# Will this change to a Trainium2 kernel pass its check?

The kernel runs 3 model parts in a row (gemma1b, dsv2, olmo1) on the 8 cores of one Trainium2 chip. It is written with Tile and Bass and kept as a source tree under src/, which a build step joins into one file. The check builds it, runs it in the instruction-level simulator with the race detector on, and compares the outputs with a reference. The source before the change passes.

## The change

~~~diff
--- a/src/phases/attention.py
+++ b/src/phases/attention.py
@@ -23,7 +23,8 @@
     inputs.load_out(k)
     for k0 in (0, 3, 6):
         inputs.load_up(k, "w_gate", 0, k0, k0 + 3)
-    inputs.load_up(k, "w_up", 0, 0, 3)
+    for k0 in (0, 3):
+        inputs.load_up(k, "w_up", 0, k0, k0 + 3)
 def turn_and_project_keys(k):
     warm(k, 12, 5)
     consts.first_gain(k)
@@ -77,8 +78,7 @@
     attend.turn_probs(k, 0, 4)
     attend.turn_probs(k, 1, 5)
     attend.mix(k, 7)
-    for k0 in (3, 6):
-        inputs.load_up(k, "w_up", 0, k0, k0 + 3, k.m["mix"].read)
+    inputs.load_up(k, "w_up", 0, 6, 9, k.m["mix"].ready)
     inputs.load_up(k, "w_gate", 1, 0, 9)
 def gemma1b_out(k):
     consts.turn_gains(k, 6)
--- a/src/phases/dsv2.py
+++ b/src/phases/dsv2.py
@@ -20,8 +20,9 @@
     lift.scale_keys(k, g, 1, b)
 def stream_for_mlp(k, part):
     if part == 0:
+        inputs.load_up(k, "gate", 0, 4, [k.m["y", 0].ready, k.m["x1", 2], k.m["y_attn"]])
         for k0 in (4, 8):
-            inputs.load_up(k, "gate", k0, k0 + 4, k.m["y", 0])
+            inputs.load_up(k, "gate", k0, k0 + 4, k.m["y", 1].ready)
     elif part == 1:
         for name, k0 in (("gate", 12), ("up", 0), ("up", 4)):
             inputs.load_up(k, name, k0, k0 + 4, k.m["kvT", 0])
--- a/src/phases/mlp.py
+++ b/src/phases/mlp.py
@@ -5,16 +5,15 @@
 UP = ((0, 2), (1, 3))
 def stream_for_dsv2(k):
     done = [k.m["x1", 2], k.m["y_attn"]]
-    inputs.load_up(k, "w_up", 1, 0, 9, k.m["hT", 1].read)
+    inputs.load_up(k, "w_up", 1, 0, 9, k.m["hT", 1].ready)
     d_inputs.load_kv(k, [k.m["mix"], k.m["kr", "q", 1], k.m["xo"]])
-    d_inputs.load_tiles(k, "w_q", 0, 16)
     inputs.load_down(k, 0, 3)
     inputs.load_down(k, 3, 7)
+    d_inputs.load_tiles(k, "w_q", 0, 16)
     d_inputs.load_tiles(k, "w_lift", 0, 4)
     d_inputs.load_tiles(k, "w_o", 0, 16)
     d_inputs.pad(k, done)
     d_inputs.zero_down(k)
-    d_inputs.load_up(k, "gate", 0, 4, done)
 def gemma1b_down(k, g, banks=(0, 1, 2)):
     for c in range(3):
         mlp.down_part(k, g, c, banks[c], c == 1)
@@ -31,21 +30,21 @@
         fold.fold_tile(k, "wq", n)
     fold.fold_lift(k)
     late(0)
+    finish.start(k, 0, 7)
+    late(1)
+    finish.end(k, 0, 4)
     fold.fold_tile(k, "wq", 6)
-    late(1)
+    late(2)
+    finish.send(k, 0, 5)
     fold.fold_tile(k, "wq", 7)
-    late(2)
+    late(3)
+    finish.start(k, 1, 6)
+    late(4)
+    finish.end(k, 1, 7)
     fold.fold_tile(k, "wq", 8)
-    finish.start(k, 0, 7)
-    late(3)
-    finish.end(k, 0, 4)
-    late(4)
-    finish.send(k, 0, 5)
-    finish.start(k, 1, 6)
     late(5)
-    finish.end(k, 1, 7)
+    finish.send(k, 1, 4)
     late(6)
-    finish.send(k, 1, 4)
     act_tables.use(k, "gelu")
     mlp.late_act(k, 2)
     act_tables.use(k, "exp")
~~~

## Review

The change moves some weight loads earlier and others later, swaps waits from read marks to ready marks, and reorders the finish and fold steps. This look opens src/phases/mlp.py to find out how the changed phase stands as a whole: which marks, banks and steps surround the moved lines?

~~~text
$ cat -n src/phases/mlp.py | sed -n '1,75p'
1	from src.common import act_tables
2	from src.dsv2 import fold
3	from src.dsv2 import inputs as d_inputs
4	from src.gemma1b import finish, inputs, mlp
5	UP = ((0, 2), (1, 3))
6	def stream_for_dsv2(k):
7	    done = [k.m["x1", 2], k.m["y_attn"]]
8	    inputs.load_up(k, "w_up", 1, 0, 9, k.m["hT", 1].read)
9	    d_inputs.load_kv(k, [k.m["mix"], k.m["kr", "q", 1], k.m["xo"]])
10	    d_inputs.load_tiles(k, "w_q", 0, 16)
11	    inputs.load_down(k, 0, 3)
12	    inputs.load_down(k, 3, 7)
13	    d_inputs.load_tiles(k, "w_lift", 0, 4)
14	    d_inputs.load_tiles(k, "w_o", 0, 16)
15	    d_inputs.pad(k, done)
16	    d_inputs.zero_down(k)
17	    d_inputs.load_up(k, "gate", 0, 4, done)
18	def gemma1b_down(k, g, banks=(0, 1, 2)):
19	    for c in range(3):
20	        mlp.down_part(k, g, c, banks[c], c == 1)
21	def gemma1b_mlp(k):
22	    up = lambda g, j: mlp.up_tile(k, g, j, UP[j % 2])
23	    late = lambda j: mlp.late_tile(k, 2, j, UP[j % 2])
24	    for n, (g, j) in enumerate([(g, j) for js in (range(4), range(4, 7)) for g in (0, 1) for j in js]):
25	        up(g, j)
26	        for i in {7: (0,), 8: (1, 2), 9: (3, 4), 10: (5,), 11: (6,), 12: (7,), 13: (8,)}.get(n, ()):
27	            fold.fold_tile(k, "wkv", i)
28	    act_tables.use(k, "exp")
29	    for n, bank in enumerate((4, 5, 6, 7, 4, 5)):
30	        mlp.down_part(k, n // 3, n % 3, bank, n % 3 == 1)
31	        fold.fold_tile(k, "wq", n)
32	    fold.fold_lift(k)
33	    late(0)
34	    fold.fold_tile(k, "wq", 6)
35	    late(1)
36	    fold.fold_tile(k, "wq", 7)
37	    late(2)
38	    fold.fold_tile(k, "wq", 8)
39	    finish.start(k, 0, 7)
40	    late(3)
41	    finish.end(k, 0, 4)
42	    late(4)
43	    finish.send(k, 0, 5)
44	    finish.start(k, 1, 6)
45	    late(5)
46	    finish.end(k, 1, 7)
47	    late(6)
48	    finish.send(k, 1, 4)
49	    act_tables.use(k, "gelu")
50	    mlp.late_act(k, 2)
51	    act_tables.use(k, "exp")
~~~

The result showed the old order in src/phases/mlp.py: fold_tile "wq" 6 to 8 and finish calls with PSUM banks 7, 4, 5, 6, 7, 4, all among the late calls on UP banks except the last, finish.send(k, 1, 4), which follows late(6). This look opens src/gemma1b/inputs.py: what does load_up do with its last argument?

~~~text
$ cat -n src/gemma1b/inputs.py | sed -n '1,80p'
1	import numpy as np
2	import concourse.bass as bass
3	from src.common.consts import NEVER, Batch, inline
4	from src.common.stream import tiles
5	from src.gemma1b.config import FF, GROUPS, HIDDEN, KT, PAD, PARTS, WINDOW
6	def masks():
7	    out = []
8	    for p in (0, 1):
9	        gap = np.arange(p, 384, 2)[:, None] - np.arange(384)[None, :]
10	        out.append(np.where((gap >= 0) & (gap < WINDOW), 0.0, NEVER))
11	    return np.stack(out, axis=1)
12	def load_x(k, *tiles_):
13	    x = k.ins["gemma1b_x"].rearrange("(i p) d -> p i d", p=128)
14	    for i in tiles_:
15	        batch = Batch(k, k.act, f"x{i}")
16	        batch.load(k.sb["x_tok"][:, i, :], x[:, i, :])
17	        k.m.setdefault("x", []).append(batch.mark())
18	def _by_row(k, name):
19	    return k.sb[name][:], k.ins[f"gemma1b_{name}"].rearrange("(p k) c -> p k c", k=KT)
20	def load_keys(k):
21	    batch = Batch(k, k.act, "w_k")
22	    batch.load(*_by_row(k, "w_k"))
23	    k.m["w_k"] = batch.mark()
24	def load_qkv(k, name, after=()):
25	    k.m[name] = k.stream.load(*_by_row(k, name), after)
26	def load_tables(k, after):
27	    k.m["cos"] = [k.stream.load(k.sb[name][:], k.ins[f"gemma1b_{name}"].rearrange("(i p) d -> p i d", p=128), after) for name in ("cos", "sin")]
28	def load_out(k):
29	    x, x48 = k.ins["gemma1b_x"], k.sb["x48"]
30	    k.m["x48"] = [k.stream.load(x48[16 * g : 16 * g + 16, :], x[bass.ds(k.sp_pid * 16 + 128 * g, 16), :]) for g in range(GROUPS)]
31	    k.m["w_o"] = k.stream.load(k.sb["w_o"][:], tiles(k.ins["gemma1b_w_o"], 0, 8))
32	def load_up(k, name, part, k0, k1, after=()):
33	    c0, c1 = PARTS[part]
34	    out = k.sb[name][:, FF * k0 : FF * k1].rearrange("p (k c) -> p k c", c=FF)[:, :, c0:c1]
35	    k.m.setdefault((name, part), []).append(k.stream.load(out, tiles(k.ins[f"gemma1b_{name}"], k0, k1)[:, :, c0:c1], after))
36	def load_down(k, k0, k1, after=()):
37	    down, n, full = k.ins["gemma1b_w_down"], HIDDEN[-1][1], min(k1, 6)
38	    if k0 < full:
39	        k.m.setdefault("w_down", []).append(k.stream.load(k.sb["w_down"][:, k0:full, :], tiles(down, k0, full), after))
40	    if k1 == 7:
41	        k.m.setdefault("w_down", []).append(k.stream.load(k.sb["w_down"][0:n, 6, :], down[768:864, :], after))
42	def pad(k):
43	    for name in ("w_gate", "w_up"):
44	        k.m["pad"] = k.pool.done(k.nc.gpsimd.memset(k.sb[name][:, KT * FF : KT * FF + PAD], 0.0))
45	def load_head_gains(k):
46	    batch = Batch(k, k.act, "gemma_gains")
47	    for i, name in enumerate(("g_kn", "g_qn")):
48	        batch.load(k.sb["head_gains"][0:1, 256 * i : 256 * i + 256], k.ins[f"gemma1b_{name}"].rearrange("(a c) -> a c", a=1))
49	    k.m["g_n"] = batch.mark()
50	def load_own(k):
51	    sb, c = k.sb, Batch(k, k.pool, "gemma_own")
52	    own, mask = bass.ds(k.pool_pid % 2, 1), inline(k, "gemma_mask", masks())
53	    for name in ("cos", "sin"):
54	        src, t = k.ins[f"gemma1b_{name}"].rearrange("(i two) d -> i two d", two=2), sb[f"{name}_q"]
55	        c.load(t[:, 0:1, :], src[0:128, own, :])
56	        c.load(t[0:64, 1:2, :], src[128:192, own, :])
57	    c.load(sb["mask"][:, 0:1, 0:256], mask[0:128, own, 0:256])
58	    c.load(sb["mask"][0:64, 1:2, :], mask[128:192, own, :])
59	    k.m["own"] = c.mark()
~~~

load_up at lines 32-35 of src/gemma1b/inputs.py sends columns c0 to c1 of FF-wide blocks to k.stream.load with the last argument as after, into k.sb[name]. This look opens src/common/stream.py: how are loads issued, and which semaphores and queue do they use?

~~~text
$ cat -n src/common/stream.py | sed -n '1,80p'
1	from src.common.lanes import Mark
2	def tiles(dram, k0, k1, p=128):
3	    return dram[p * k0 : p * k1, :].rearrange("(k p) c -> p k c", p=p)
4	class Stream:
5	    def __init__(self, k, depth=16):
6	        self.k, self.depth, self.count = k, depth, 0
7	        self.ring = [k.tc.alloc_semaphore(f"stream{i}") for i in range(depth)]
8	    def load(self, out, in_, after=()):
9	        sp = self.k.sp
10	        sp.wait(after)
11	        turn, slot = divmod(self.count, self.depth)
12	        self.count += 1
13	        if turn:
14	            sp.wait(Mark(self.ring[slot], 16 * turn))
15	        sp.eng.dma_start(out=out, in_=in_).then_inc(self.ring[slot], 16)
16	        return Mark(self.ring[slot], 16 * (turn + 1))
~~~

src/common/stream.py showed a ring of 16 semaphores with waits on SP before a DMA. Several of the changed loads wait for marks named ready or read. This look searches src/ for both attributes: where are they defined, and who uses them?

~~~text
$ grep -rnE '\.ready\b|\.read\b|ready=|read=|\bread\b.*ready|ready.*\bread\b' src
src/olmo1/project.py:38:    dve.wait(k.m["o_qkv"], k.m["o_scale"], k.m["rows", "y0_2"].read)
src/gemma1b/finish.py:39:    k.m["y0 read"] = k.m["rows", f"y0_{g}"].read
src/phases/last.py:56:    inputs.load_values(k, 4, k.m["rows", "y0_2"].read)
src/phases/last.py:57:    inputs.load_values(k, 5, k.m["d_y", 1, 1].read)
src/phases/mlp.py:8:    inputs.load_up(k, "w_up", 1, 0, 9, k.m["hT", 1].read)
src/phases/attention.py:81:        inputs.load_up(k, "w_up", 0, k0, k0 + 3, k.m["mix"].read)
src/common/exchange.py:15:        mark.read = Mark(read, pool.eng.remote_dma_broadcast_local_sem_inc)
src/common/exchange.py:16:        mark.ready = after
src/common/exchange.py:17:        self.all_read.append(mark.read)
src/dsv2/attend.py:13:    k.act.wait(k.m["y", 2].read if g else None)
src/dsv2/attend.py:29:    k.act.wait(t, k.m["d_mix", 0].read if g else None)
~~~

The grep put ready and read at lines 15-17 of src/common/exchange.py. This look opens that file: what exactly do ready and read stand for, and who increments them?

~~~text
$ cat -n src/common/exchange.py | sed -n '1,70p'
1	from concourse import mybir
2	from src.common.lanes import Mark
3	F32 = mybir.dt.float32
4	class Exchange:
5	    def __init__(self, k):
6	        self.k, self.sends = k, 0
7	        self.all_read = []
8	    def _send(self, after, out, in_, **word):
9	        pool = self.k.pool
10	        pool.wait(after)
11	        n, self.sends = self.sends, self.sends + 1
12	        arrived, read = self.k.tc.alloc_semaphore(f"arrived{n}"), self.k.tc.alloc_semaphore(f"read{n}")
13	        trigger = pool.eng.remote_dma_broadcast_einops(out, in_, remote_sem=arrived, local_sem=read, **word)
14	        mark = Mark(arrived, trigger.ins.remote_sem_inc())
15	        mark.read = Mark(read, pool.eng.remote_dma_broadcast_local_sem_inc)
16	        mark.ready = after
17	        self.all_read.append(mark.read)
18	        return mark
19	    def prime(self):
20	        sb = self.k.sb
21	        if "prime_src" not in sb.tensors:
22	            self.k.m["prime_src"] = self.k.pool.done(self.k.nc.gpsimd.memset(sb.tiny("prime_src", [128, 2], F32)[:], 0.0))
23	        landing = sb.tiny(f"prime{self.sends}", [128, 8, 2], F32)
24	        self.all_read.append(self.gather(landing[:], sb["prime_src"][:], "R p c -> S p R c", after=[self.k.m["prime_src"]]))
25	    def gather(self, out, in_, word, after=()):
26	        return self._send(after, out, in_, repeat=word)
27	    def scatter(self, out, in_, word, after=()):
28	        return self._send(after, out, in_, rearrange=word)
~~~

Ready is the list of marks a send itself waits for, while read is a local semaphore raised once the send has read its source. The byte positions of w_up, w_gate, gate, hT and the tensors they may overlie are not known yet. This look searches src/ for the names of the weight tiles: where is SBUF laid out, and at which lines are w_up, w_gate, w_q and w_down placed?

~~~text
$ grep -rnE '"w_up"|"w_gate"|"w_q"|"w_down"|w_up|w_gate' src
src/main.py:10:        "gemma1b_w_q": (None, HEADS), "gemma1b_w_gate": (None, ALL), "gemma1b_w_up": (None, ALL), "gemma1b_w_down": (ALL, None),
src/main.py:12:        "dsv2_w_gate": (None, ALL), "dsv2_w_up": (None, ALL), "dsv2_w_down": (ALL, None),
src/gemma1b/inputs.py:39:        k.m.setdefault("w_down", []).append(k.stream.load(k.sb["w_down"][:, k0:full, :], tiles(down, k0, full), after))
src/gemma1b/inputs.py:41:        k.m.setdefault("w_down", []).append(k.stream.load(k.sb["w_down"][0:n, 6, :], down[768:864, :], after))
src/gemma1b/inputs.py:43:    for name in ("w_gate", "w_up"):
src/gemma1b/mlp.py:6:    for w, bank in zip(("w_gate", "w_up"), banks):
src/gemma1b/mlp.py:11:        if w == "w_gate":
src/gemma1b/mlp.py:19:    for w, bank, out in (("w_gate", banks[0], sb["gate2"]), ("w_up", banks[1], sb[f"hid{g}"])):
src/gemma1b/mlp.py:42:    pe.wait(k.m["w_down"], k.banks.free[bank])
src/gemma1b/mlp.py:46:            t = mm(k, k.banks.acc(bank, 128, 128, 128 * (m - 3 * c)), sb["w_down"][0:size, j, 128 * m : 128 * m + 128], sb[f"hid{g}"][0:size, j, :],
src/gemma1b/plan.py:7:        ("w_q", [128, 9, 256], BF), ("w_o", [128, 8, 1152], BF))
src/gemma1b/plan.py:8:    row("B", 0, ("w_gate", [128, KT * FF + PAD], BF), ("w_up", [128, KT * FF + PAD], BF), ("w_down", [128, 7, 1152], BF))
src/phases/mlp.py:8:    inputs.load_up(k, "w_up", 1, 0, 9, k.m["hT", 1].read)
src/phases/mlp.py:10:    d_inputs.load_tiles(k, "w_q", 0, 16)
src/phases/attention.py:21:    inputs.load_qkv(k, "w_q")
src/phases/attention.py:25:        inputs.load_up(k, "w_gate", 0, k0, k0 + 3)
src/phases/attention.py:26:    inputs.load_up(k, "w_up", 0, 0, 3)
src/phases/attention.py:81:        inputs.load_up(k, "w_up", 0, k0, k0 + 3, k.m["mix"].read)
src/phases/attention.py:82:    inputs.load_up(k, "w_gate", 1, 0, 9)
src/dsv2/inputs.py:16:    out = {"w_q": "d_wq_raw", "w_lift": "d_lift", "w_o": "d_wo"}[name]
~~~

The grep placed w_up at line 8 of src/gemma1b/plan.py. Which tiles share bytes with w_up, w_gate and w_down there?

~~~text
$ cat -n src/gemma1b/plan.py | sed -n '1,70p'
1	from src.common.kit import BF, F32
2	from src.gemma1b.config import EACH, FF, GROUPS, KT, OWN, PAD
3	BLOCK = 8704
4	def place(k):
5	    row = k.sb.row
6	    row("A", 0, ("x_tok", [128, 3, 1152], BF), ("xT", [128, 9, 384], BF), ("w_k", [128, 9, 256], BF), ("w_v", [128, 9, 256], BF),
7	        ("w_q", [128, 9, 256], BF), ("w_o", [128, 8, 1152], BF))
8	    row("B", 0, ("w_gate", [128, KT * FF + PAD], BF), ("w_up", [128, KT * FF + PAD], BF), ("w_down", [128, 7, 1152], BF))
9	    row("C", 22656, ("junk", [128, 3, 1152], BF), ("x48", [48, 1152], BF))
10	    at = row("D", 0, ("mask", [128, 2, 384], BF), ("cos", [128, 3, 128], BF), ("sin", [128, 3, 128], BF), ("head_gains", [1, 512], BF),
11	             ("ck", [128, 3, 256], F32), ("sk", [128, 3, 256], F32), ("cq", [128, 2, 256], F32), ("sq", [128, 2, 256], F32),
12	             ("kT", [128, 2, 384], BF), ("qT", [128, 2, 192], BF), ("v", [128, 3, 256], BF), ("t1", [128, 2, 256], F32),
13	             ("t2", [128, 2, 256], F32), ("kr", [128, 2, 256], BF), ("prob", [128, 2, 384], F32), ("probn", [128, 2, 384], BF),
14	             ("probT", [128, 3, 192], BF))
15	    at = row("D", at, ("mix_src", [128, 8, 2, 24], BF), ("mix", [128, 8, 2, 24], BF), ("cos_q", [128, 2, 128], BF), ("sin_q", [128, 2, 128], BF))
16	    assert at <= 32768
17	    at = row("D", 32768, ("xo", [128, KT, OWN], BF), ("x1", [128, KT, OWN], F32), ("nsq", [128, KT, OWN], BF), ("yg", [128, KT, OWN], F32))
18	    for g in range(GROUPS):
19	        at = row("D", at, (f"h_src{g}", [128, KT, EACH], BF), (f"yr_src{g}", [128, KT + 2, EACH], BF))
20	    at = row("D", at, ("y0_tok", [16, 1152], BF))
21	    assert at <= 43712
22	    for g in range(GROUPS):
23	        row("D", BLOCK * g, (f"hT{g}", [128, 8, KT, EACH], BF), (f"hid{g}", [128, 7, 128], BF), (f"y_src{g}", [128, 8, KT, EACH], BF),
24	            (f"y_dst{g}", [128, 8, KT, EACH], BF))
25	    row("D", BLOCK * 2 + 2304 + 1792, ("gate2", [128, 7, 128], BF))
26	    row("D", BLOCK * GROUPS, ("act1", [128, 2, 128], BF))
~~~

The plan showed w_gate, w_up and w_down in zone B and hT, hid and y tiles in zone D. The DeepSeek tiles such as d_wq_raw appeared at line 16 of src/dsv2/inputs.py without a position. This look searches src/ for every row and place call: in which files and rows is SBUF laid out?

~~~text
$ grep -rnE '\brow\(|def row|\.place\(|def place|\.tiny\(|d_wq_raw' src
src/olmo1/project.py:6:    temp = sb.tiny("o_rot_t", [128, 128], F32)
src/olmo1/project.py:10:    k.m["o_rot"] = stt(dve, sb.tiny("o_rot", [128, 128], BF)[:], k.c["swap128"], k.g["sin"], temp[:], ALU.mult, ALU.add)
src/olmo1/project.py:12:    k.m["ones_f"] = k.pool.done(k.nc.gpsimd.memset(sb.tiny("ones_f", [128, 1], F32)[:], 1.0))
src/olmo1/project.py:31:    scale = sb.tiny("o_scale", [128, 48], F32)
src/olmo1/plan.py:2:def place(k):
src/olmo1/plan.py:4:    row("B", 0, ("o_kT", [128, 96, 128], BF), ("o_w", [128, 16, 768], BF))
src/olmo1/plan.py:5:    row("C", 0, ("o_keys", [128, 4, 16, 128], BF))
src/olmo1/plan.py:6:    at = row("C", 0, ("o_v0", [128, 64, 128], BF), ("y1T", [128, 8, 2, 48], BF), ("o_c", [128, 16, 48], BF), ("o_sq", [128, 16, 48], BF),
src/olmo1/plan.py:9:    row("D", 36864, ("o_v1", [128, 16, 128], BF))
src/olmo1/plan.py:10:    at = row("D", 46272, ("o_v2", [128, 16, 128], BF), ("o_wo", [128, 16, 256], BF))
src/olmo1/plan.py:12:    at = row("D", 40960, ("o_e", [96, 128], F32), ("o_p", [96, 128], BF), ("o_pT", [128, 96], BF), ("o_qk", [128, 4, 48], BF),
src/olmo1/plan.py:15:    row("D", 25600, ("o_cg", [128, 16, 48], BF))
src/olmo1/plan.py:16:    row("D", 31232, ("o_s", [128, 96], F32))
src/olmo1/attend.py:19:    top, e_new, total, w = (sb.tiny(f"o_{n}", [PAIRS, 1], F32) for n in ("top", "e_new", "total", "w_new"))
src/olmo1/out.py:9:    y2 = sb.tiny("y2b", [128, 2, 48], BF)
src/olmo1/out.py:12:def rows(k, bank):
src/olmo1/out.py:13:    tok = k.sb.tiny("y2_tok", [48, 256], BF)
src/main.py:19:    gemma_plan.place(k)
src/main.py:20:    dsv2_plan.place(k)
src/main.py:21:    olmo1_plan.place(k)
src/gemma1b/turn_x.py:20:    k.m["pick"] = copy(k.dve, k.sb.tiny("pick", [128, 64], F32)[:], k.c["ident"][:, bass.ds(k.dve_pid % 2, 64, step=2)])
src/gemma1b/turn_x.py:24:        sb.tiny("x_ssq", [128, 3], F32)
src/gemma1b/turn_x.py:36:    w, r, ew = (sb.tiny(n, [128, 3], F32) for n in ("x_w", "x_r", "x_ew"))
src/gemma1b/turn_x.py:45:    out, dest = k.banks.acc(bank, 128, 2), sb.tiny("q_ew", [128, 2], F32)
src/gemma1b/plan.py:4:def place(k):
src/gemma1b/plan.py:6:    row("A", 0, ("x_tok", [128, 3, 1152], BF), ("xT", [128, 9, 384], BF), ("w_k", [128, 9, 256], BF), ("w_v", [128, 9, 256], BF),
src/gemma1b/plan.py:8:    row("B", 0, ("w_gate", [128, KT * FF + PAD], BF), ("w_up", [128, KT * FF + PAD], BF), ("w_down", [128, 7, 1152], BF))
src/gemma1b/plan.py:9:    row("C", 22656, ("junk", [128, 3, 1152], BF), ("x48", [48, 1152], BF))
src/gemma1b/plan.py:10:    at = row("D", 0, ("mask", [128, 2, 384], BF), ("cos", [128, 3, 128], BF), ("sin", [128, 3, 128], BF), ("head_gains", [1, 512], BF),
src/gemma1b/plan.py:15:    at = row("D", at, ("mix_src", [128, 8, 2, 24], BF), ("mix", [128, 8, 2, 24], BF), ("cos_q", [128, 2, 128], BF), ("sin_q", [128, 2, 128], BF))
src/gemma1b/plan.py:17:    at = row("D", 32768, ("xo", [128, KT, OWN], BF), ("x1", [128, KT, OWN], F32), ("nsq", [128, KT, OWN], BF), ("yg", [128, KT, OWN], F32))
src/gemma1b/plan.py:19:        at = row("D", at, (f"h_src{g}", [128, KT, EACH], BF), (f"yr_src{g}", [128, KT + 2, EACH], BF))
src/gemma1b/plan.py:20:    at = row("D", at, ("y0_tok", [16, 1152], BF))
src/gemma1b/plan.py:23:        row("D", BLOCK * g, (f"hT{g}", [128, 8, KT, EACH], BF), (f"hid{g}", [128, 7, 128], BF), (f"y_src{g}", [128, 8, KT, EACH], BF),
src/gemma1b/plan.py:25:    row("D", BLOCK * 2 + 2304 + 1792, ("gate2", [128, 7, 128], BF))
src/gemma1b/plan.py:26:    row("D", BLOCK * GROUPS, ("act1", [128, 2, 128], BF))
src/gemma1b/finish.py:28:def rows(k, g, banks):
src/gemma1b/qkv.py:32:        sb.tiny("h_ssq", [128, 5], F32), sb.tiny("h_rr", [128, 5], F32)
src/gemma1b/out.py:34:    sq, yg, scale = sb["nsq"], sb["yg"], sb.tiny("n_scale", [128, OWN], F32)
src/common/arena.py:27:    def row(self, zone, at, *items):
(78 lines in all)
~~~

In zone D o_v1 at 36864 covers h_src1. The search also showed dsv2_plan.place at line 20 of src/main.py. This look opens src/dsv2/plan.py, beside the other plans: where do the gate, up, d_wq_raw and yr tiles lie?

~~~text
$ cat -n src/dsv2/plan.py | sed -n '1,60p'
1	from src.common.kit import BF, F32
2	from src.dsv2.config import FF, GROUPS, PAD
3	def place(k):
4	    row = k.sb.row
5	    row("C", 0, ("d_wq", [128, 9, 384], BF), ("d_wkv", [128, 9, 192], BF), ("d_lift", [128, 4, 512], BF), ("d_wo", [128, 16, 256], BF),
6	        ("d_down", [128, 6, 2048], BF))
7	    at = row("C", 24704, ("d_wq_raw", [128, 16, 384], BF), ("d_wkv_raw", [128, 16, 192], BF))
8	    assert at <= k.sb.at["d_down"] + 5 * 4096
9	    row("A", 0, ("d_gate", [128, 16 * FF + PAD], BF), ("d_up", [128, 16 * FF + PAD], BF))
10	    at = row("D", 43712, *((f"yr{h}", [128, 8, 11, 16], BF) for h in (0, 1)),
11	             *((f"kvT{h}", [128, 512], BF) for h in (0, 1)), *((f"kv_src{h}", [128, 64], BF) for h in (0, 1)),
12	             *((f"k_raw{h}", [128, 128], BF) for h in (0, 1)))
13	    at = row("D", at, ("qn", [128, 2, 256], BF), ("q_raw", [128, 256], BF), ("q_rot", [128, 256], BF), ("d_t1", [128, 128], F32),
14	        ("d_t2", [128, 128], F32), ("d_cosT", [128, 256], BF), ("d_sinT", [128, 256], BF), ("d_mix_src", [128, 2, 128], BF),
15	        ("k_rot", [128, 256], BF), ("kn", [128, 2, 256], BF), ("fold", [128, 384], F32))
16	    assert k.sb.at["fold"] == 58304 and at <= 60096
17	    row("D", 60096, ("x2", [128, 2, 256], F32))
18	    row("D", 0, ("lat_sq0", [128, 4, 128], BF), ("lat_r0", [128, 128], F32), ("d_prob0", [128, 2, 128], F32), ("d_probn0", [128, 2, 128], BF),
19	        ("d_probT0", [128, 2, 128], BF), ("d_v", [128, 2, 256], BF), ("d_mix0", [128, 8, 2, 128], BF))
20	    row("D", 8704, ("lat_sq1", [128, 4, 128], BF), ("lat_r1", [128, 128], F32), ("d_probn1", [128, 2, 256], BF), ("d_probT1", [128, 2, 256], BF))
21	    row("D", 13312, ("d_mix1", [128, 8, 2, 128], BF))
22	    row("D", 17408, ("xg1", [128, 8, 258], BF), ("d_prob1", [128, 2, 256], F32))
23	    row("D", 27136, ("xg0", [128, 8, 258], BF), ("xg_src", [128, 2, 258], BF))
24	    row("D", 12288, ("x2_sq", [128, 2, 256], BF))
25	    row("D", 0, ("r2", [128, 256], F32), ("d_a", [128, 6, 128], BF))
26	    row("D", 3584, ("y1_tok", [128, 2, 256], BF), *((f"d_hid{g}", [128, 6, n], BF) for g, (_, n) in enumerate(GROUPS)), ("y1b", [128, 2, 256], BF))
27	    row("D", 8704, *((f"d_y_src{g}", [128, 8, 2, n], BF) for g, (_, n) in enumerate(GROUPS)))
28	    for g, place_ in enumerate((58560, 43712, 32768)):
29	        row("D", place_, (f"d_y_dst{g}", [128, 8, 2, GROUPS[g][1]], BF))
~~~

d_gate lies at byte 0 of zone A and d_up after it, in the zone of gemma x_tok to w_o; d_wq_raw starts at byte 24704 of zone C, where d_down also lies. The gate load moved from src/phases/mlp.py line 17 to stream_for_mlp in src/phases/dsv2.py, with the ready list of y 0 added to its waits. If y 1 is not set when part 0 runs, the build breaks; this look asks where stream_for_mlp, stream_for_dsv2 and gemma1b_down are called, and where y, x1, y_attn, hT and mix are set?

~~~text
$ grep -rnE 'stream_for_mlp|stream_for_dsv2|gemma1b_down\(|gemma1b_out\(|gemma1b_mlp\(|k\.m\["(y|x1|hT)"|"y_attn"|m\["mix"\]|all_read|m\["xo"\]|m\["xg"' src
src/gemma1b/mlp.py:7:        pe.wait(k.m["hT", g], k.m[w, int(j > 3)], k.m["pad"], k.banks.free[bank])
src/gemma1b/mlp.py:20:        k.pe.wait(k.m["hT", g], k.banks.free[bank])
src/gemma1b/mlp.py:55:        k.m["y", g] = k.exchange.scatter(sb[f"y_dst{g}"][:], sb[f"y_src{g}"][:], "R p S k t -> S p R k t", after=[k.m["y part", g, i] for i in range(3)])
src/gemma1b/mlp.py:58:    k.pe.wait(k.m["y", g], k.banks.free[bank])
src/gemma1b/turn_x.py:58:    k.m["xo"] = k.banks.free[bank] = copy(k.dve, k.sb["xo"][:], k.banks.turn(bank, 128, 432).rearrange("p (k t) -> p k t", k=KT))
src/gemma1b/attend.py:41:    k.m["mix"] = k.exchange.scatter(sb["mix"][:].rearrange("p r h t -> p r (h t)"), sb["mix_src"][:].rearrange("p s h t -> p s (h t)"),
src/gemma1b/out.py:9:    k.pe.wait(k.m["w_o"], k.m["mix"], k.banks.free[bank])
src/gemma1b/out.py:14:    k.m["y_attn"] = t
src/gemma1b/out.py:37:        k.m["norm sq"].append(squares(k, y[:, g], k.m["y_attn"], natural(sq[:])[:, g]))
src/gemma1b/out.py:49:    k.dve.wait(a, k.m["xo"])
src/gemma1b/out.py:50:    a = k.m["x1", g] = tt(k.dve, sb["x1"][:, :, t], yg, sb["xo"][:, :, t], ALU.add)
src/gemma1b/out.py:54:    k.m["x1 sq", g] = squares(k, k.sb["x1"][:, :, own(g)], k.m["x1", g], norm_room(k, g)[0])
src/gemma1b/out.py:60:    before = k.m["hT", 1] if g == 2 else None
src/gemma1b/out.py:61:    k.m["hT", g] = k.exchange.gather(sb[f"hT{g}"][:], sb[f"h_src{g}"][:], "R p k t -> S p R k t", after=[a, before])
src/phases/last.py:86:    k.pool.wait(k.exchange.all_read)
src/phases/mlp.py:6:def stream_for_dsv2(k):
src/phases/mlp.py:7:    done = [k.m["x1", 2], k.m["y_attn"]]
src/phases/mlp.py:8:    inputs.load_up(k, "w_up", 1, 0, 9, k.m["hT", 1].read)
src/phases/mlp.py:9:    d_inputs.load_kv(k, [k.m["mix"], k.m["kr", "q", 1], k.m["xo"]])
src/phases/mlp.py:18:def gemma1b_down(k, g, banks=(0, 1, 2)):
src/phases/mlp.py:21:def gemma1b_mlp(k):
src/phases/attention.py:81:        inputs.load_up(k, "w_up", 0, k0, k0 + 3, k.m["mix"].read)
src/phases/attention.py:83:def gemma1b_out(k):
src/phases/dsv2.py:21:def stream_for_mlp(k, part):
src/phases/dsv2.py:24:            inputs.load_up(k, "gate", k0, k0 + 4, k.m["y", 0])
src/phases/dsv2.py:32:        inputs.load_down(k, range(6), k.m["xg", 0])
src/phases/dsv2.py:37:    gemma1b_down(k, 2)
src/phases/dsv2.py:38:    stream_for_mlp(k, 1)
src/phases/dsv2.py:46:    stream_for_mlp(k, 2)
src/phases/dsv2.py:72:    stream_for_mlp(k, 3)
src/schedule.py:4:    attention.gemma1b_out(k)
src/schedule.py:5:    mlp.stream_for_dsv2(k)
src/schedule.py:6:    mlp.gemma1b_mlp(k)
src/schedule.py:7:    dsv2.stream_for_mlp(k, 0)
src/schedule.py:13:    k.pool.wait(k.exchange.all_read)
src/common/exchange.py:7:        self.all_read = []
src/common/exchange.py:17:        self.all_read.append(mark.read)
src/common/exchange.py:24:        self.all_read.append(self.gather(landing[:], sb["prime_src"][:], "R p c -> S p R c", after=[self.k.m["prime_src"]]))
src/dsv2/mlp.py:6:    k.pe.wait(k.m["d_pad"], k.m[w], k.m["xg", h], k.banks.free[bank])
src/dsv2/attend.py:13:    k.act.wait(k.m["y", 2].read if g else None)
(42 lines in all)
~~~

src/schedule.py runs stream_for_mlp part 0 at line 7, after gemma1b_mlp at line 6, and y is set at line 55 of src/gemma1b/mlp.py. This look opens that file: is y 1 set inside gemma1b_mlp, and which banks and tiles do late_tile and total use?

~~~text
$ cat -n src/gemma1b/mlp.py | sed -n '1,75p'
1	from src.common.kit import ACT, ALU
2	from src.common.ops import act_copy, activate, copy, mm, tt
3	from src.gemma1b.config import EACH, FF, HIDDEN, KT
4	def up_tile(k, g, j, banks):
5	    sb, pe, (h0, size), slot = k.sb, k.pe, HIDDEN[j], j % 2
6	    for w, bank in zip(("w_gate", "w_up"), banks):
7	        pe.wait(k.m["hT", g], k.m[w, int(j > 3)], k.m["pad"], k.banks.free[bank])
8	        for kt in range(KT):
9	            t = mm(k, k.banks.acc(bank, 128, 128), sb[w][:, FF * kt + h0 : FF * kt + h0 + 128], sb[f"hT{g}"][:, :, kt, :],
10	                   kt == 0, kt == KT - 1, mark=kt == KT - 1)
11	        if w == "w_gate":
12	            k.act.wait(t, k.m.get(("act1 free", slot)))
13	            a = k.banks.free[bank] = activate(k, sb["act1"][0:size, slot, :], k.banks.acc(bank, size, 128), ACT.Gelu_apprx_tanh)
14	    k.dve.wait(a, t)
15	    e = tt(k.dve, sb[f"hid{g}"][0:size, j, :], sb["act1"][0:size, slot, :], k.banks.acc(banks[1], size, 128), ALU.mult)
16	    k.banks.free[banks[1]] = k.m["act1 free", slot] = k.m["hid", g, j] = e
17	def late_tile(k, g, j, banks):
18	    sb, (h0, size) = k.sb, HIDDEN[j]
19	    for w, bank, out in (("w_gate", banks[0], sb["gate2"]), ("w_up", banks[1], sb[f"hid{g}"])):
20	        k.pe.wait(k.m["hT", g], k.banks.free[bank])
21	        for kt in range(KT):
22	            t = mm(k, k.banks.acc(bank, 128, 128), sb[w][:, FF * kt + h0 : FF * kt + h0 + 128], sb[f"hT{g}"][:, :, kt, :],
23	                   kt == 0, kt == KT - 1, mark=kt == KT - 1)
24	        k.dve.wait(t)
25	        k.m["late", g] = k.banks.free[bank] = copy(k.dve, out[0:size, j, :], k.banks.acc(bank, size, 128))
26	    k.m["up done", g] = t
27	def late_act(k, g):
28	    sb, size = k.sb, HIDDEN[-1][1]
29	    parts = ((slice(0, 128), slice(0, 6)), (slice(0, size), slice(6, 7)))
30	    k.act.wait(k.m["late", g])
31	    for rows, tiles in parts:
32	        a = activate(k, sb["gate2"][rows, tiles, :], sb["gate2"][rows, tiles, :], ACT.Gelu_apprx_tanh)
33	    k.dve.wait(a)
34	    for rows, tiles in parts:
35	        hid = sb[f"hid{g}"][rows, tiles, :]
36	        e = tt(k.dve, hid, sb["gate2"][rows, tiles, :], hid, ALU.mult)
37	    for j in range(len(HIDDEN)):
38	        k.m["hid", g, j] = e
39	def down_part(k, g, c, bank, on_act):
40	    sb, pe = k.sb, k.pe
41	    y = k.banks.acc(bank, 128, 384).rearrange("p (m s t) -> p m s t", m=3, s=8)
42	    pe.wait(k.m["w_down"], k.banks.free[bank])
43	    for m in range(3 * c, 3 * c + 3):
44	        for j, (_, size) in enumerate(HIDDEN):
45	            pe.wait(k.m["hid", g, j])
46	            t = mm(k, k.banks.acc(bank, 128, 128, 128 * (m - 3 * c)), sb["w_down"][0:size, j, 128 * m : 128 * m + 128], sb[f"hid{g}"][0:size, j, :],
47	                   j == 0, j == 6, mark=j == 6)
48	    lane = k.act if on_act else k.dve
49	    lane.wait(t)
50	    out = sb[f"y_src{g}"][:, :, 3 * c : 3 * c + 3, :].rearrange("p s m t -> p m s t")
51	    e = k.banks.free[bank] = act_copy(k, out, y) if on_act else copy(k.dve, out, y)
52	    k.m["y part", g, c] = e
53	    if c == 2:
54	        k.m["down", g] = t
55	        k.m["y", g] = k.exchange.scatter(sb[f"y_dst{g}"][:], sb[f"y_src{g}"][:], "R p S k t -> S p R k t", after=[k.m["y part", g, i] for i in range(3)])
56	def total(k, g, bank):
57	    y = k.banks.acc(bank, 128, KT * EACH)
58	    k.pe.wait(k.m["y", g], k.banks.free[bank])
59	    for r in range(8):
60	        t = mm(k, y, k.c["ident"], k.sb[f"y_dst{g}"][:, r, :, :], r == 0, r == 7, mark=r == 7)
61	    return y.rearrange("p (k t) -> p k t", k=KT), t
~~~

down_part sets y 1 at n equal to 5 of line 29 in src/phases/mlp.py, so y 1 exists by part 0; late_tile frees UP banks 0 to 3 by DVE copies, and PE waits for a bank's free mark before each run of nine matmuls. This look opens src/gemma1b/out.py, where the search for the marks showed the wait for mix and the places that set y_attn, x1 and hT: which waits and sends stand there?

~~~text
$ cat -n src/gemma1b/out.py | sed -n '1,70p'
1	from src.common.kit import ALU, F32
2	from src.common.norms import column_sums, over_tiles, over_tokens, squares, token_scale
3	from src.common.ops import mm, rsqrt, tt
4	from src.common.warm import warm
5	from src.gemma1b.config import D, EACH, KT, OWN
6	def w_o(k, bank):
7	    sb = k.sb
8	    y = k.banks.acc(bank, 128, 432).rearrange("p (k t) -> p k t", k=KT)
9	    k.pe.wait(k.m["w_o"], k.m["mix"], k.banks.free[bank])
10	    for m in range(KT):
11	        for j in range(8):
12	            h, half = divmod(j, 2)
13	            t = mm(k, y[:, m, :], sb["w_o"][:, j, 128 * m : 128 * m + 128], sb["mix"][:, 2 * h : 2 * h + 2, half, :], j == 0, j == 7, mark=j == 7)
14	    k.m["y_attn"] = t
15	def own(g):
16	    return slice(EACH * g, EACH * g + EACH)
17	def norm_room(k, g):
18	    return k.sb["nsq"][:, :, own(g)], k.sb["yg"][:, :, own(g)]
19	def norm_start(k, g, y, ready, gain):
20	    sq, yg = norm_room(k, g)
21	    a = k.m["norm sq", g] = squares(k, y, ready, sq)
22	    k.dve.wait(a, k.m["gains"])
23	    k.m["norm gained", g] = tt(k.dve, yg, y, over_tokens(gain, EACH), ALU.mult)
24	    return k.m["norm gained", g]
25	def norm_end(k, g, bank):
26	    (sq, yg), scale = norm_room(k, g), k.sb["n_scale"][:, own(g)]
27	    c = token_scale(k, sq, k.m["norm sq", g], scale, D, bank)
28	    k.dve.wait(k.m["norm gained", g], c)
29	    return tt(k.dve, yg, yg, over_tiles(scale, KT), ALU.mult)
30	def first_norm(k, y_bank, bank):
31	    sb, order = k.sb, "p k (r g t) -> p g k t r"
32	    y = k.banks.acc(y_bank, 128, 432).rearrange("p (k c) -> p k c", k=KT).rearrange(order, r=2, g=3)
33	    natural = lambda a: a.rearrange("p k (g t r) -> p g k t r", g=3, r=2)
34	    sq, yg, scale = sb["nsq"], sb["yg"], sb.tiny("n_scale", [128, OWN], F32)
35	    k.m["norm sq"] = []
36	    for g in range(3):
37	        k.m["norm sq"].append(squares(k, y[:, g], k.m["y_attn"], natural(sq[:])[:, g]))
38	    gain = k.g["g_a2"].unsqueeze(2).unsqueeze(3).to_broadcast([128, KT, EACH // 2, 2])
39	    k.dve.wait(k.m["norm sq"], k.m["gains"])
40	    for g in range(3):
41	        k.m["norm gained", g] = k.banks.free[y_bank] = tt(k.dve, natural(yg[:])[:, g], y[:, g], gain, ALU.mult)
42	    sums, t = column_sums(k, bank, [sq[:, i, :] for i in range(KT)], sb["ones"][:], k.m["norm sq"])
43	    k.act.wait(t)
44	    k.m["scale1"] = k.banks.free[bank] = rsqrt(k, scale[:], scale[:], sums, 1.0 / D, sb["eps"][:])
45	def second_start(k, g):
46	    sb, t, (_, yg) = k.sb, own(g), norm_room(k, g)
47	    k.dve.wait(k.m["norm gained", g], k.m["scale1"])
48	    a = tt(k.dve, yg, yg, over_tiles(sb["n_scale"][:, t], KT), ALU.mult)
49	    k.dve.wait(a, k.m["xo"])
50	    a = k.m["x1", g] = tt(k.dve, sb["x1"][:, :, t], yg, sb["xo"][:, :, t], ALU.add)
51	    k.dve.wait(a)
52	    k.m["x1 gained", g] = tt(k.dve, yg, sb["x1"][:, :, t], over_tokens(k.g["g_m"], EACH), ALU.mult)
53	def second_squares(k, g):
54	    k.m["x1 sq", g] = squares(k, k.sb["x1"][:, :, own(g)], k.m["x1", g], norm_room(k, g)[0])
55	def second_end(k, g, bank):
56	    sb, (sq, yg), scale = k.sb, norm_room(k, g), k.sb["n_scale"][:, own(g)]
57	    c = token_scale(k, sq, k.m["x1 sq", g], scale, D, bank)
58	    k.dve.wait(k.m["x1 gained", g], c)
59	    a = tt(k.dve, sb[f"h_src{g}"][:], yg, over_tiles(scale, KT), ALU.mult)
60	    before = k.m["hT", 1] if g == 2 else None
61	    k.m["hT", g] = k.exchange.gather(sb[f"hT{g}"][:], sb[f"h_src{g}"][:], "R p k t -> S p R k t", after=[a, before])
62	def residual(k, y_bank, banks):
63	    first_norm(k, y_bank, banks[0])
64	    warm(k, 3, 5)
65	    second_start(k, 0)
66	    second_squares(k, 0)
67	    second_start(k, 1)
68	    second_end(k, 0, banks[1])
69	    warm(k, 2, 5)
70	    second_squares(k, 1)
~~~

mix_src and h_src1 lost a wait on their read marks. In zone D o_v1 at 36864 covers h_src1, while the plan lines read show xg0 at 27136 over mix_src. The lines read leave the detector's treatment of a remote source read as the weakest point, likely covered by the later exchanges. Does the changed kernel pass the check on these lines?

## Verdict

1. The change reorders SP weight loads, replaces read and arrival waits with ready lists, and interleaves finish, late and fold steps differently.
2. Zone A (d_gate over gemma tiles): the first d_gate load carried x1 2 and y_attn. It still does, ahead of the other gate loads on SP.
3. Zone B: plan.py lists w_gate, w_up and w_down there; o_kT and o_w come later. up_tile waits for the w_gate and w_up loads, down_part for those of w_down.
4. Zone C: d_wq_raw still follows load_kv's waits on SP.
5. Queues: stream.py waits for the slot's previous turn, issued earlier on SP. y 0 and y 1 are sent at line 30 of phases/mlp.py, before finish.start, and set before part 0 (schedule.py line 7). No cycle appears.
6. PSUM: total and late_tile wait for free marks. The order between finish steps is unchanged.
7. Weightiest risk: SP no longer waits for the reads of mix_src and h_src1. xg0 later covers mix_src and o_v1 covers h_src1. Both come after further all-core exchanges; src/gemma1b/out.py line 9 waits for mix, up_tile for hT. No read line states the detector's rule on source reads, so this stays partly open and is likely safe.

Forecast: passes.

## The check

~~~text
tile_stack_gemma1b_dsv2_olmo1.py: 47 modules, 1728 lines
Relative error of output 0 in the simulator: 4.993e-03
Relative error of output 1 in the simulator: 6.619e-03
Relative error of output 2 in the simulator: 7.562e-03
1 passed
~~~

## What the pass rests on

The check passed. The moved finish.start(k, 0, 7) now follows late(0) directly, so the bank wait at line 58 of src/gemma1b/mlp.py may be what orders bank 7. This look prints src/common/ops.py: do mm and copy wait on anything themselves, which would hide the loss of that wait?

~~~text
$ grep -rnE . src/common/ops.py
1:from src.common.kit import ACT, X
2:def mm(k, out, lhsT, rhs, start, stop, mark=False):
3:    inst = k.nc.tensor.matmul(out, lhsT=lhsT, rhs=rhs, start=start, stop=stop)
4:    return k.pe.done(inst) if mark else None
5:def turn(k, out, in_, ident, mark=False):
6:    inst = k.nc.tensor.transpose(out, in_, ident)
7:    return k.pe.done(inst) if mark else None
8:def activate(k, out, in_, func, scale=1.0, bias=None, accum=None):
9:    kw = {} if bias is None else {"bias": bias}
10:    return k.act.done(k.nc.scalar.activation(out, in_, func, scale=scale, accum_out=accum, **kw))
11:def act_copy(k, out, in_, scale=1.0):
12:    return activate(k, out, in_, ACT.Copy, scale=scale)
13:def tt(lane, out, a, b, op):
14:    return lane.done(lane.eng.tensor_tensor(out=out, in0=a, in1=b, op=op))
15:def ts(lane, out, a, s1, op0, s2=None, op1=None):
16:    if op1 is None:
17:        return lane.done(lane.eng.tensor_scalar(out=out, in0=a, scalar1=s1, scalar2=None, op0=op0))
18:    return lane.done(lane.eng.tensor_scalar(out=out, in0=a, scalar1=s1, scalar2=s2, op0=op0, op1=op1))
19:def stt(lane, out, a, s, b, op0, op1):
20:    return lane.done(lane.eng.scalar_tensor_tensor(out=out, in0=a, scalar=s, in1=b, op0=op0, op1=op1))
21:def rsqrt(k, out, log, a, scale, eps):
22:    t = activate(k, log, a, ACT.Ln, scale=scale, bias=eps)
23:    k.act.wait(t)
24:    return activate(k, out, log, ACT.Exp, scale=-0.5)
25:def copy(lane, out, a):
26:    return lane.done(lane.eng.tensor_copy(out=out, in_=a))
27:def rowmax(k, out, a):
28:    return k.dve.done(k.nc.vector.reduce_max(out=out, in_=a, axis=X))
~~~

ops.py showed that mm and copy add no wait, so the free mark at line 58 of src/gemma1b/mlp.py guards bank 7 for total. The patch drops it for group 0. Does the check then report an unordered pair on that bank?

For group 0, total starts PE matmuls in bank 7, which the DVE copy of down part n=3 still reads. The free mark of bank 7 orders the two. In the changed order late(0) is the only late step between; it waits for bank marks from the last up tiles, set before n=3, and the arrival of y 0 covers just parts n=0 to 2. The former late(2) would have waited for the copies of late(0), later on DVE than that copy. Without the mark the race detector should report RaceCondition or a PSUM bank conflict.

~~~diff
--- a/src/gemma1b/mlp.py
+++ b/src/gemma1b/mlp.py
@@ -55,7 +55,7 @@
         k.m["y", g] = k.exchange.scatter(sb[f"y_dst{g}"][:], sb[f"y_src{g}"][:], "R p S k t -> S p R k t", after=[k.m["y part", g, i] for i in range(3)])
 def total(k, g, bank):
     y = k.banks.acc(bank, 128, KT * EACH)
-    k.pe.wait(k.m["y", g], k.banks.free[bank])
+    k.pe.wait(k.m["y", g], k.banks.free[bank] if g else None)
     for r in range(8):
         t = mm(k, y, k.c["ident"], k.sb[f"y_dst{g}"][:, r, :, :], r == 0, r == 7, mark=r == 7)
     return y.rearrange("p (k t) -> p k t", k=KT), t
~~~

The build should succeed, and the run likely fails with a PSUM bank conflict: the race detector should name bank 7, a DVE tensor_copy at line 51 and a PE matmul at line 60 of src/gemma1b/mlp.py.

~~~text
tile_stack_gemma1b_dsv2_olmo1.py: 47 modules, 1728 lines
E   concourse.bass_interp.WorkerRaceCondition: Worker process crashed during simulation: 2 (exit code 1), 3 (exit code 1), 4 (exit code 1), 8 (exit code 1)
E   Worker 2 raised bass_rust.PsumBankConflict: PSUM bank conflict (core 1): PE WRITE(bank7) and the earlier DVE READ(bank7) both use PSUM bank 7, partitions 0-31, and nothing orders them: the earlier instruction is DVE instruction #112 and engine PE is only synchronized with DVE instructions through #108. Two engines may not access one 2048-byte PSUM bank within the same 32-partition quadrant at the same time, reads included and whether or not their bytes overlap (here partitions 0-127 on DVE and 0-127 on PE): the bank is one single-ported RAM per partition and the hardware does not arbitrate. On trn2 the NEFF runs to completion and NRT reports TRAINIUM_NC_ERROR_TYPE_PSUM_COLLISION (NRT_EXEC_COMPLETED_WITH_ERR, code 1004), a colliding read can return corrupted data and a colliding Activation or DVE write is mostly dropped; measured for every pairing of a PE write, an Activation read or write and a DVE read or write in one block, clean across quadrants and across banks. Order the two with a semaphore wait, or put them on different banks. (neuron-cc's scheduler fences such pairs, in a
E   Prior Instruction I-1462 : DVE TensorCopy wait:S[lane_pe]>=94 out=[dt.bfloat16@timed_kernel/y_src1_143_set:[[1152, 128], [16, 3], [144, 8], [1, 16]]] in=[dt.float32@bank7_set:[[512, 128], [1, 384]]]  update:S[lane_dve]++1 layer=timed_kernel
E   Current Instruction I-1558 :  PE Matmult wait:S[arrived5]>=16 out=[dt.float32@bank7_set:[[512, 128], [1, 144]]] in=[dt.bfloat16@timed_kernel/y_dst0_140_set:[[1152, 128], [1, 144]], dt.bfloat16@timed_kernel/ident_240_set:[[128, 128], [1, 128]]] start_tensor_calc=True stop_tensor_calc=False tile_size=(128, 128) tile_position=(0, 0)  layer=timed_kernel
E   Prior READ AP: PhysicalAccessPattern(ap=[[512, 128], [1, 384]], offset=0, dtype=dt.float32, dynamic_ap_info=None, memref='bank7', memsetref='bank7_set', shape_register=None, bass_ap=None)
E   Current WRITE AP: PhysicalAccessPattern(ap=[[512, 128], [1, 144]], offset=0, dtype=dt.float32, dynamic_ap_info=None, memref='bank7', memsetref='bank7_set', shape_register=None, bass_ap=None)
E   Prior Instruction Traceback:
E     File "test_sim_stack_gemma1b_dsv2_olmo1.py", line 1161, in test_tile_stack_gemma1b_dsv2_olmo1
E       _rtest()
E     File "test_sim_stack_gemma1b_dsv2_olmo1.py", line 867, in test_tile_stack_gemma1b_dsv2_olmo1
E       _ret = tile_stack_gemma1b_dsv2_olmo1_kernel(tc, ins, outs)
E     File "src/main.py:26, in tile_stack_gemma1b_dsv2_olmo1_kernel
E       schedule__run(k)
E     File "src/schedule.py:6, in schedule__run
E       phases_mlp__gemma1b_mlp(k)
E     File "src/phases/mlp.py:29, in phases_mlp__gemma1b_mlp
E       gemma1b_mlp__down_part(k, n // 3, n % 3, bank, n % 3 == 1)
E     File "src/gemma1b/mlp.py:51, in gemma1b_mlp__down_part
E       e = k.banks.free[bank] = common_ops__act_copy(k, out, y) if on_act else common_ops__copy(k.dve, out, y)
E     File "src/common/ops.py:26, in common_ops__copy
E       return lane.done(lane.eng.tensor_copy(out=out, in_=a))
E   Current Instruction Traceback:
E     File "test_sim_stack_gemma1b_dsv2_olmo1.py", line 1161, in test_tile_stack_gemma1b_dsv2_olmo1
E       _rtest()
E     File "test_sim_stack_gemma1b_dsv2_olmo1.py", line 867, in test_tile_stack_gemma1b_dsv2_olmo1
E       _ret = tile_stack_gemma1b_dsv2_olmo1_kernel(tc, ins, outs)
E     File "src/main.py:26, in tile_stack_gemma1b_dsv2_olmo1_kernel
E       schedule__run(k)
E     File "src/schedule.py:6, in schedule__run
E       phases_mlp__gemma1b_mlp(k)
E     File "src/phases/mlp.py:33, in phases_mlp__gemma1b_mlp
E       gemma1b_finish__start(k, 0, 7)
E     File "src/gemma1b/finish.py:8, in gemma1b_finish__start
E       y, ready = gemma1b_mlp__total(k, g, bank)
E     File "src/gemma1b/mlp.py:60, in gemma1b_mlp__total
E       t = common_ops__mm(k, y, k.c["ident"], k.sb[f"y_dst{g}"][:, r, :, :], r == 0, r == 7, mark=r == 7)
E     File "src/common/ops.py:3, in common_ops__mm
E       inst = k.nc.tensor.matmul(out, lhsT=lhsT, rhs=rhs, start=start, stop=stop)
E   (The other workers' errors are in this exception's `raised`, and on stderr.)
1 failed
~~~

## Why

In the changed src/phases/mlp.py, finish.start(k, 0, 7) follows late(0) directly. The PE matmuls of total for group 0 write PSUM bank 7, which the DVE copy of down part n=3 reads. The wait on k.banks.free[bank] at line 58 of src/gemma1b/mlp.py orders the two. With that mark dropped for group 0, the run ended in PsumBankConflict: the copy was DVE instruction #112, PE was synchronized with DVE only through #108, and the printed wait of the matmul names arrived5 alone. The runs do not isolate the moved loads, the ready lists or the remaining reordering; they passed together.

In these runs, the kernel held with total waiting for both the arrival of y and the bank's free mark, and failed when group 0 of the changed kernel kept just the arrival.

Read before the verdict: src/phases/mlp.py:1-75, src/gemma1b/inputs.py:1-80, src/common/stream.py:1-80, src/common/exchange.py:1-70, src/gemma1b/plan.py:1-70, src/dsv2/plan.py:1-60, src/gemma1b/mlp.py:1-75, src/gemma1b/out.py:1-70.
